# Will this change to a Trainium2 kernel pass its check?

The kernel runs 3 model parts in a row (vitl, musicgen, llama1b) on the 8 cores of one Trainium2 chip. It is written with Tile and Bass and kept as a source tree under src/, which a build step joins into one file. The check builds it, runs it in the instruction-level simulator with the race detector on, and compares the outputs with a reference. The source before the change passes.

## The change

~~~diff
--- a/src/common/exchange.py
+++ b/src/common/exchange.py
@@ -26,6 +26,6 @@
         self._arrives(slot + w.h, inc, out)
     def normed(self, w):
         self.gather_half(4, w, w.yn, w.norm)
-    def result(self, w, out, slot):
-        self.gather_half(slot, w, w.top, out)
+    def result(self, w, rows, out, slot):
+        self.gather_half(slot, w, rows, out)
 
--- a/src/common/mlp.py
+++ b/src/common/mlp.py
@@ -1,13 +1,10 @@
 from src.common.mix import send_tile
 from src.common.ops import group, tile
 def up_half(k, s, w, weight, act):
-    for pair in (0, 1):
-        bank = k.banks.of(w.h, pair, 1)
-        for i in (0, 1):
-            m = 2 * pair + i
-            group(k, s, bank[:, 192 * i : 192 * i + 192], [(weight[:, j, 128 * m : 128 * m + 128], w.hT[:, j, :]) for j in range(8)])
-        for i in (0, 1):
-            act(s, w, 2 * pair + i, bank[:, 192 * i : 192 * i + 192])
+    for m in range(4):
+        bank = k.banks.of(w.h, m // 2, m % 2)[:, 0:192]
+        group(k, s, bank, [(weight[:, j, 128 * m : 128 * m + 128], w.hT[:, j, :]) for j in range(8)])
+        act(s, w, m, bank)
 def down_half(k, s, w, weight):
     for t in (0, 1):
         send_tile(k, s, w, t, [(w.hidT[:, m, tile(t)], weight[:, m, :]) for m in range(4)])
--- a/src/common/owner.py
+++ b/src/common/owner.py
@@ -18,24 +18,22 @@
             if t == 1:
                 s.pe(ins)
     return banks
-def top_part(k, s, w, banks, done):
+def top_part(k, s, top, banks, done):
     nc = k.nc
     for i in (1, 0):
         nc.scalar.wait_ge(*done(i))
-        a = s.act(nc.scalar.activation(out=w.top[:, LR[i]], in_=banks[i], func=F.Copy))
-    s.ends(s.act, w.top)
+        a = s.act(nc.scalar.activation(out=top[:, LR[i]], in_=banks[i], func=F.Copy))
+    s.ends(s.act, top)
     return a
-def own_norm(k, s, w, banks, eps, low, meanwhile):
+def own_norm(k, s, w, out, banks, eps, low):
     nc, m = k.nc, w.moments
     nc.vector.wait_ge(s.pe.sem, s.pe.n)
     stat = s.dve(nc.vector.bn_stats(out=m.raw[0:OWN, 0, :], in_=banks[0]))
     pe, act, dve = s.pe, s.act, s.dve
-    top = top_part(k, s, w, banks, lambda i: (pe.sem, pe.n) if i else (dve.sem, stat))
+    top = top_part(k, s, out, banks, lambda i: (pe.sem, pe.n) if i else (dve.sem, stat))
     nc.vector.wait_ge(act.sem, top - 1)
     s.dve(nc.vector.bn_stats(out=m.raw[0:OWN, 1, :], in_=banks[1]))
     r, b = scales(k, s, m, OWN, eps)
-    if meanwhile is not None:
-        meanwhile(s)
     if w.h:
         nc.scalar.wait_ge(s.pool.sem, b)
         s.act(nc.scalar.activation(out=w.yn[:, LEFT], in_=banks[0], func=F.Identity, bias=m.rs[0:OWN, 1:2], scale=m.rs[0:OWN, 0:1]))
@@ -49,24 +47,23 @@
     s.ends(s.act, w.yn)
     if low:
         nc.vector.wait_ge(act.sem, a)
-        s.dve(nc.vector.tensor_tensor(out=w.low[:, LEFT], in0=banks[0], in1=w.top[:, LEFT], op=A.subtract))
-        s.dve(nc.vector.tensor_tensor(out=w.low[:, RIGHT], in0=banks[1], in1=w.top[:, RIGHT], op=A.subtract))
-def own(k, name, w, residual, eps=None, low=False, meanwhile=None):
+        s.dve(nc.vector.tensor_tensor(out=w.low[:, LEFT], in0=banks[0], in1=out[:, LEFT], op=A.subtract))
+        s.dve(nc.vector.tensor_tensor(out=w.low[:, RIGHT], in0=banks[1], in1=out[:, RIGHT], op=A.subtract))
+def own(k, name, w, residual, eps=None, low=False, out=None):
+    out = w.top if out is None else out
     with k.section(name) as s:
         banks = sum_rows(k, s, w, residual)
         if eps is None:
             pe, n = s.pe, s.pe.n
-            top_part(k, s, w, banks, lambda i: (pe.sem, n))
-            if meanwhile is not None:
-                meanwhile(s)
+            top_part(k, s, out, banks, lambda i: (pe.sem, n))
         else:
-            own_norm(k, s, w, banks, eps, low, meanwhile)
+            own_norm(k, s, w, out, banks, eps, low)
             s.until(s.dve, *w.moments.all())
             s.until(s.pool, *w.moments.all(), k.consts.power)
             s.until(s.act, w.moments.rs)
         for count in (s.act, s.dve):
             s.until(count, k.banks.of(w.h, 0, 0), k.banks.of(w.h, 0, 1))
         s.until(s.pe, *w.recv, k.consts.sel)
-        s.until(s.dve, *([w.low, w.top] if low else []))
-        s.until(s.pe, *k.tensors_of(*(x for pair in residual for x in pair), but=[w.top, w.low] if low else [w.top]))
+        s.until(s.dve, *([w.low, out] if low else []))
+        s.until(s.pe, *k.tensors_of(*(x for pair in residual for x in pair), but=[out, w.low] if low else [out]))
 
--- a/src/musicgen/attn.py
+++ b/src/musicgen/attn.py
@@ -2,11 +2,10 @@
 from src.common.mix import mix_half
 from src.common.project import q_and_k, values
 from src.common.softmax import softmax_half
-def heads(k, p, h, flip=True):
+def heads(k, p, h):
     w = k.half[h]
     with k.section(f"mg_heads{h}") as s:
-        if flip:
-            flip_half(k, s, w)
+        flip_half(k, s, w)
         flipped(k, s, w)
         hT = lambda j: w.hT[:, j, :]
         q_and_k(k, s, w, hT, p.wq, p.wk, p.bias[:, 0:1], p.bias[:, 1:2])
--- a/src/musicgen/cross.py
+++ b/src/musicgen/cross.py
@@ -3,17 +3,19 @@
 from src.common.project import q_and_k
 from src.common.softmax import softmax_half
 from src.musicgen.config import SOURCE
-def rows(k, p, h, flip=True):
-    w, nc = k.half[h], k.nc
-    with k.section(f"mg_cross_rows{h}") as s:
-        if flip:
-            flip_half(k, s, w)
+def query(k, p, h):
+    w = k.half[h]
+    with k.section(f"mg_query{h}") as s:
+        flip_half(k, s, w)
         flipped(k, s, w)
         q_and_k(k, s, w, lambda j: w.hT[:, j, :], p.cq, None, p.cbias[:], None)
-        nc.tensor.wait_ge(s.dve.sem, s.dve.n)
+        s.until(s.pe, p.cq)
+        s.until(s.dve, w.qT, p.cbias, k.banks.of(h, 0, 1))
+def rows(k, p, h):
+    w = k.half[h]
+    with k.section(f"mg_cross_rows{h}") as s:
         softmax_half(k, s, w, lambda t: [(p.kT, SOURCE)])
-        s.until(s.pe, p.cq, p.kT)
-        s.until(s.dve, p.cbias)
+        s.until(s.pe, p.kT)
 def mix(k, p, h):
     w = k.half[h]
     with k.section(f"mg_cross_mix{h}") as s:
--- a/src/musicgen/mlp.py
+++ b/src/musicgen/mlp.py
@@ -1,11 +1,10 @@
 from src.common.flip import flip_half, flipped
 from src.common.mlp import down_half, up_half
 from src.common.ops import F
-def up(k, p, h, flip=True):
+def up(k, p, h):
     w, nc = k.half[h], k.nc
     with k.section(f"mg_up{h}") as s:
-        if flip:
-            flip_half(k, s, w)
+        flip_half(k, s, w)
         flipped(k, s, w)
         def act(s, w, m, bank):
             nc.scalar.wait_ge(s.pe.sem, s.pe.n)
@@ -13,7 +12,7 @@
         up_half(k, s, w, p.up, act)
         s.ends(s.act, w.hidT)
         s.until(s.pe, p.up)
-        s.until(s.act, p.ubias, k.banks.of(h, 0, 1), k.banks.of(h, 1, 1))
+        s.until(s.act, p.ubias, *k.banks.half(h))
 def down(k, p, h):
     w = k.half[h]
     with k.section(f"mg_down{h}") as s:
--- a/src/musicgen/own.py
+++ b/src/musicgen/own.py
@@ -1,11 +1,11 @@
 from src.common.owner import own
 from src.musicgen.config import EPS
-def after_attention(k, p, h, meanwhile=None):
+def after_attention(k, p, h, before):
     w = k.half[h]
-    own(k, f"mg_own{h}", w, [(k.consts.ident[0:24, 0:24], w.top)], EPS, low=True, meanwhile=meanwhile)
-def after_cross(k, p, h, meanwhile=None):
+    own(k, f"mg_own{h}", w, [(k.consts.ident[0:24, 0:24], before)], EPS, low=True)
+def after_cross(k, p, h):
     w, eye = k.half[h], k.consts.ident[0:24, 0:24]
-    own(k, f"mg_own_cross{h}", w, [(eye, w.top), (eye, w.low)], EPS, low=True, meanwhile=meanwhile)
+    own(k, f"mg_own_cross{h}", w, [(eye, w.top), (eye, w.low)], EPS, low=True)
 def result(k, p, h):
     w, eye = k.half[h], k.consts.ident[0:24, 0:24]
     own(k, f"mg_out{h}", w, [(eye, w.top), (eye, w.low)])
--- a/src/musicgen/prepare.py
+++ b/src/musicgen/prepare.py
@@ -21,9 +21,6 @@
     return [([p.wq, p.wk, p.wv], p.vec, "b_a", p.bias, None), ([p.cq], p.vec, "b_c", p.cbias, None)]
 def later_products(p):
     return [([p.up], p.vec, "b_m", p.ubias, None)]
-def heads(k, p):
-    fold.scale(k, "mg_scale_a", [p.wq, p.wk, p.wv], p.vec, "g_a")
-def later(k, p):
-    fold.scale(k, "mg_scale_c", [p.cq], p.vec, "g_c")
-    fold.scale(k, "mg_scale_m", [p.up], p.vec, "g_m")
+def scale(k, p, name, gain):
+    fold.scale(k, f"mg_scale_{name}", [getattr(p, name)], p.vec, gain)
 
--- a/src/schedule.py
+++ b/src/schedule.py
@@ -41,9 +41,8 @@
     first, second = k.half
     x, llama = k.x, l.loads()
     enter(k, v, m, l, llama)
-    for h in (0, 1):
-        vitl_attn.rows(k, v, h)
     for w in k.half:
+        vitl_attn.rows(k, v, w.h)
         vitl_attn.mix(k, v, w.h)
         x.scatter_half(w)
     fold.products(k, "vitl_fold", [vitl_mlp.products(v)], 3)
@@ -56,39 +55,49 @@
         x.normed(w)
     consts.preload(k, F.Sigmoid)
     fold.products(k, "mg_fold", mg_prepare.products(m), 3)
+    k.stream.pump(m.loads()[9:], "mg_load_mlp", behind=[second.norm])
+    vitl_mlp.up(k, v, 0)
+    vitl_mlp.down(k, v, 0)
+    x.scatter_half(first)
     fold.biases(k, "mg_fold_out", mg_prepare.products(m), 3)
-    mg_prepare.source(k, m)
-    k.stream.pump(m.loads()[9:], "mg_load_mlp", behind=[second.norm])
-    for w in k.half:
-        vitl_mlp.up(k, v, w.h)
-        vitl_mlp.down(k, v, w.h)
-        x.scatter_half(w)
-    mg_prepare.heads(k, m)
+    mg_prepare.scale(k, m, "wq", "g_a")
+    vitl_mlp.up(k, v, 1)
+    mg_prepare.scale(k, m, "wk", "g_a")
+    vitl_mlp.down(k, v, 1)
+    x.scatter_half(second)
+    mg_prepare.scale(k, m, "wv", "g_a")
     for w in k.half:
         vitl_own.result(k, v, w.h)
         x.normed(w)
     consts.preload(k, F.Exp)
+    mg_prepare.source(k, m)
+    for w in k.half:
+        x.result(w, v.y[w.h], w.rows, 6)
     k.stream.pump(llama[0:2], "llama_load0", behind=[second.norm])
-    for h in (0, 1):
-        mg_attn.heads(k, m, h)
-        mg_attn.rows(k, m, h)
-    for w in k.half:
-        mg_attn.mix(k, m, w.h)
-        x.scatter_half(w)
-    for w in k.half:
-        x.result(w, w.rows, 6)
+    mg_attn.heads(k, m, 0)
+    mg_attn.rows(k, m, 0)
+    mg_attn.heads(k, m, 1)
+    mg_attn.mix(k, m, 0)
+    x.scatter_half(first)
+    mg_attn.rows(k, m, 1)
     fold.products(k, "mg_fold_m", mg_prepare.later_products(m), 3)
     fold.biases(k, "mg_fold_m_out", mg_prepare.later_products(m), 3)
-    mg_prepare.later(k, m)
+    mg_prepare.scale(k, m, "cq", "g_c")
+    mg_attn.mix(k, m, 1)
+    x.scatter_half(second)
     for w in k.half:
-        mg_own.after_attention(k, m, w.h)
+        mg_own.after_attention(k, m, w.h, v.y[w.h])
         x.normed(w)
     k.stream.pump(llama[2:4], "llama_load2", behind=[second.norm])
-    for h in (0, 1):
-        mg_cross.rows(k, m, h)
-    for w in k.half:
-        mg_cross.mix(k, m, w.h)
-        x.scatter_half(w)
+    mg_cross.query(k, m, 0)
+    mg_cross.rows(k, m, 0)
+    mg_cross.query(k, m, 1)
+    mg_cross.mix(k, m, 0)
+    x.scatter_half(first)
+    mg_cross.rows(k, m, 1)
+    mg_prepare.scale(k, m, "up", "g_m")
+    mg_cross.mix(k, m, 1)
+    x.scatter_half(second)
     store(k, outs[0], 0, first.rows)
     store(k, outs[0], 1, second.rows)
     for w in k.half:
@@ -102,18 +111,18 @@
     mg_mlp.up(k, m, 1)
     l.vec.widen()
     mg_own.result(k, m, 0)
-    x.result(first, first.rows1, 4)
+    x.result(first, first.top, first.rows1, 4)
     mg_mlp.down(k, m, 1)
     x.scatter_half(second)
     consts.preload(k, F.Silu)
+    llama_rows.pick(k, l)
     k.stream.pump(llama[6:12], "llama_load6", behind=[first.rows1])
     llama_rows.flip(k, l)
-    llama_rows.pick(k, l)
     store(k, outs[1], 0, first.rows1)
     llama_rows.scale(k, l)
     llama_gate.gate(k, l)
     mg_own.result(k, m, 1)
-    x.result(second, second.rows1, 4)
+    x.result(second, second.top, second.rows1, 4)
     store(k, outs[1], 1, second.rows1)
     for q in (0, 1):
         llama_down.down(k, l, q)
--- a/src/vitl/mlp.py
+++ b/src/vitl/mlp.py
@@ -10,11 +10,10 @@
         s.dve(k.nc.vector.tensor_scalar(out=p.bgate[:], in0=p.bup[:], scalar1=GATE, scalar2=None, op0=A.mult))
         s.until(s.dve, p.bup, p.bgate)
     fold.scale(k, "vitl_scale", [p.up], p.vec, "g_m")
-def up(k, p, h, flip=True):
+def up(k, p, h):
     w, nc, freed = k.half[h], k.nc, {}
     with k.section(f"vitl_up{h}") as s:
-        if flip:
-            flip_half(k, s, w)
+        flip_half(k, s, w)
         flipped(k, s, w)
         def act(s, w, m, bank):
             gate = p.gate[m % 2]
@@ -22,16 +21,13 @@
             if m >= 2:
                 nc.scalar.wait_ge(s.dve.sem, freed[m - 2])
             n = s.act(nc.scalar.activation(out=gate[:], in_=bank, func=F.Sigmoid, bias=p.bgate[:, m : m + 1], scale=GATE))
-            if m % 2:
-                nc.vector.wait_ge(s.act.sem, n)
-                for i in (m - 1, m):
-                    src = k.banks.of(w.h, m // 2, 1)[:, 192 * (i % 2) : 192 * (i % 2) + 192]
-                    freed[i] = s.dve(nc.vector.scalar_tensor_tensor(out=w.hidT[:, i, :], in0=src, scalar=p.bup[:, i : i + 1], in1=p.gate[i % 2][:], op0=A.add, op1=A.mult))
+            nc.vector.wait_ge(s.act.sem, n)
+            freed[m] = s.dve(nc.vector.scalar_tensor_tensor(out=w.hidT[:, m, :], in0=bank, scalar=p.bup[:, m : m + 1], in1=gate[:], op0=A.add, op1=A.mult))
         up_half(k, s, w, p.up, act)
         s.ends(s.dve, w.hidT)
         s.until(s.pe, p.up)
         s.until(s.act, p.bgate)
-        s.until(s.dve, p.bup, *p.gate, k.banks.of(h, 0, 1), k.banks.of(h, 1, 1))
+        s.until(s.dve, p.bup, *p.gate, *k.banks.half(h))
 def down(k, p, h):
     w = k.half[h]
     with k.section(f"vitl_down{h}") as s:
--- a/src/vitl/own.py
+++ b/src/vitl/own.py
@@ -4,7 +4,7 @@
 def after_attention(k, p, h):
     eye, ones = k.consts.ident[0:24, 0:24], k.consts.ones[:]
     own(k, f"vitl_own{h}", k.half[h], [(eye, p.xown[h]), (ones, p.bo)], EPS, low=True)
-def result(k, p, h, meanwhile=None):
+def result(k, p, h):
     w, eye = k.half[h], k.consts.ident[0:24, 0:24]
-    own(k, f"vitl_out{h}", w, [(eye, w.top), (eye, w.low), (k.consts.ones[:], p.bdown)], NEXT_EPS, meanwhile=meanwhile)
+    own(k, f"vitl_out{h}", w, [(eye, w.top), (eye, w.low), (k.consts.ones[:], p.bdown)], NEXT_EPS, out=p.y[h])
 
--- a/src/vitl/plan.py
+++ b/src/vitl/plan.py
@@ -14,6 +14,7 @@
         self.n = [entry(f"xn{c}", [128, 1024]) for c in range(3)]
         self.hT = entry("xT", [128, 8, 384])
         self.xown = [entry(f"xown{h}", [OWN, 1024]) for h in (0, 1)]
+        self.y = [a.place("vitl_entry", f"vitl_y{h}", [OWN, 1024], BF16, at=2048 * h) for h in (0, 1)]
         self.bo, self.bdown = entry("vitl_bo", [1, 1024]), entry("vitl_bdown", [1, 1024])
         self.gate = [a.place("flipT", f"vitl_gate{t}", [128, 192], F32, at=1536 * t) for t in (0, 1)]
         self.moments = [Moments(k, "vitl_entry", f"mx{c}") for c in range(3)]
~~~

## Review

The diff moves the vitl result rows into a new tensor vitl_y placed in vitl_entry and reorders src/schedule.py. What is the order of sections in the first 80 lines of src/schedule.py before the change?

~~~text
$ cat -n src/schedule.py | sed -n '1,80p'
1	import concourse.bass as bass
2	from concourse import mybir
3	from src.common import consts, fold
4	from src.common.core import Core
5	from src.common.exchange import Exchange
6	from src.common.ops import BF16, F
7	from src.common.stream import Stream
8	from src.common.work import Half
9	from src.llama1b import down as llama_down
10	from src.llama1b import gate as llama_gate
11	from src.llama1b import rows as llama_rows
12	from src.llama1b.plan import Plan as LlamaPlan
13	from src.musicgen import attn as mg_attn
14	from src.musicgen import cross as mg_cross
15	from src.musicgen import mlp as mg_mlp
16	from src.musicgen import own as mg_own
17	from src.musicgen import prepare as mg_prepare
18	from src.musicgen.plan import Plan as MgPlan
19	from src.vitl import attn as vitl_attn
20	from src.vitl import enter as vitl_enter
21	from src.vitl import mlp as vitl_mlp
22	from src.vitl import own as vitl_own
23	from src.vitl.plan import Plan as VitlPlan
24	E = mybir.EngineType
25	def store(k, out, h, rows):
26	    for t in (0, 1):
27	        at = 96 * (2 * h + t)
28	        k.nc.sync.dma_start(out=out[at : at + 96, :], in_=rows[:, t, :])
29	def run(tc, ins, outs):
30	    k = Core(tc, ins, outs)
31	    k.ds = bass.ds
32	    k.stream = Stream(k)
33	    k.half = [Half(k, h) for h in (0, 1)]
34	    k.flipT = [k.arena.place("flipT", f"flipT{t}", [128, 768], BF16) for t in (0, 1)]
35	    v, m, l = VitlPlan(k), MgPlan(k), LlamaPlan(k)
36	    k.x = Exchange(k, [t for w in k.half for t in (*w.recv, w.norm, w.rows, w.rows1)])
37	    with tc.manual_schedule(engines={E.Activation, E.DVE, E.Pool, E.SP}):
38	        stages(k, v, m, l, outs)
39	    k.x.close()
40	def stages(k, v, m, l, outs):
41	    first, second = k.half
42	    x, llama = k.x, l.loads()
43	    enter(k, v, m, l, llama)
44	    for h in (0, 1):
45	        vitl_attn.rows(k, v, h)
46	    for w in k.half:
47	        vitl_attn.mix(k, v, w.h)
48	        x.scatter_half(w)
49	    fold.products(k, "vitl_fold", [vitl_mlp.products(v)], 3)
50	    v.vec.widen()
51	    m.vec.widen()
52	    fold.biases(k, "vitl_fold_out", [vitl_mlp.products(v)], 3)
53	    vitl_mlp.prepare(k, v)
54	    for w in k.half:
55	        vitl_own.after_attention(k, v, w.h)
56	        x.normed(w)
57	    consts.preload(k, F.Sigmoid)
58	    fold.products(k, "mg_fold", mg_prepare.products(m), 3)
59	    fold.biases(k, "mg_fold_out", mg_prepare.products(m), 3)
60	    mg_prepare.source(k, m)
61	    k.stream.pump(m.loads()[9:], "mg_load_mlp", behind=[second.norm])
62	    for w in k.half:
63	        vitl_mlp.up(k, v, w.h)
64	        vitl_mlp.down(k, v, w.h)
65	        x.scatter_half(w)
66	    mg_prepare.heads(k, m)
67	    for w in k.half:
68	        vitl_own.result(k, v, w.h)
69	        x.normed(w)
70	    consts.preload(k, F.Exp)
71	    k.stream.pump(llama[0:2], "llama_load0", behind=[second.norm])
72	    for h in (0, 1):
73	        mg_attn.heads(k, m, h)
74	        mg_attn.rows(k, m, h)
75	    for w in k.half:
76	        mg_attn.mix(k, m, w.h)
77	        x.scatter_half(w)
78	    for w in k.half:
79	        x.result(w, w.rows, 6)
80	    fold.products(k, "mg_fold_m", mg_prepare.later_products(m), 3)
~~~

The diff places vitl_y at offset 2048 times h in vitl_entry. Which tensors does src/vitl/plan.py place in that region, and in what order?

~~~text
$ cat -n src/vitl/plan.py | sed -n '1,60p'
1	from src.common.norm import Moments
2	from src.common.ops import BF16, F32, OWN
3	from src.common.vectors import Columns, Vectors, over_channels
4	class Plan:
5	    def __init__(self, k):
6	        a, ins = k.arena, k.ins
7	        i = self.ins = {n.removeprefix("vitl_"): ins[n] for n in ins if n.startswith("vitl_")}
8	        self.wq, self.wk, self.wv = (a.place(f"vitl_{n}", f"vitl_{n}", [128, 8, 128], BF16) for n in ("wq", "wk", "wv"))
9	        self.wo = a.place("vitl_wo", "vitl_wo", [128, 1024], BF16)
10	        self.up = a.place("vitl_up", "vitl_up", [128, 8, 512], BF16)
11	        self.down = a.place("vitl_down", "vitl_down", [128, 4, 1024], BF16)
12	        entry = lambda name, shape, dtype=BF16: a.place("vitl_entry", name, shape, dtype)
13	        self.x = [entry(f"x{c}", [128, 1024]) for c in range(3)]
14	        self.n = [entry(f"xn{c}", [128, 1024]) for c in range(3)]
15	        self.hT = entry("xT", [128, 8, 384])
16	        self.xown = [entry(f"xown{h}", [OWN, 1024]) for h in (0, 1)]
17	        self.bo, self.bdown = entry("vitl_bo", [1, 1024]), entry("vitl_bdown", [1, 1024])
18	        self.gate = [a.place("flipT", f"vitl_gate{t}", [128, 192], F32, at=1536 * t) for t in (0, 1)]
19	        self.moments = [Moments(k, "vitl_entry", f"mx{c}") for c in range(3)]
20	        c = over_channels
21	        self.first = Vectors(k, "vitl", [("g_a", c(i["g_a"][:])), ("b_a", c(i["b_a"][:]))])
22	        self.vec = Vectors(k, "vitl_m", [("g_m", c(i["g_m"][:])), ("b_m", c(i["b_m"][:]))])
23	        self.cols = Columns(k, "vitl", [(n, i[b][:].unsqueeze(0)) for n, b in (("bq", "b_q"), ("bk", "b_k"), ("bv", "b_v"), ("bup", "b_up"))])
24	        self.bup = a.place("const", "vitl_up_bias", [128, 4], F32)
25	        self.bgate = a.place("const", "vitl_gate_bias", [128, 4], F32)
26	    def loads(self):
27	        i = self.ins
28	        t = lambda n: i[n][:, :].rearrange("(p j) e -> p j e", j=8)
29	        return [(self.wk, t("w_k")), (self.wq, t("w_q")), (self.wv, t("w_v")), (self.wo, i["w_o"][:, :]), (self.up, t("w_up")),
30	                (self.bo, i["b_o"][:].unsqueeze(0)), (self.down, i["w_down"][:, :].rearrange("(m p) e -> p m e", p=128)),
31	                (self.bdown, i["b_down"][:].unsqueeze(0))]
~~~

Which files does src/ hold, so that the lines deciding memory, counts and queues can be found?

~~~text
$ wc -l src/*
    1 src/NAME
    1 src/__init__.py
  206 src/build.py
    1 src/common/__init__.py
   50 src/common/arena.py
   12 src/common/banks.py
   52 src/common/consts.py
   46 src/common/core.py
   30 src/common/exchange.py
   26 src/common/flip.py
   32 src/common/fold.py
   51 src/common/mix.py
   14 src/common/mlp.py
   20 src/common/norm.py
   15 src/common/ops.py
   71 src/common/owner.py
   16 src/common/project.py
   40 src/common/softmax.py
   33 src/common/stream.py
   51 src/common/vectors.py
    7 src/common/warm.py
   22 src/common/work.py
    1 src/llama1b/__init__.py
    3 src/llama1b/config.py
   37 src/llama1b/down.py
   28 src/llama1b/gate.py
   31 src/llama1b/plan.py
   36 src/llama1b/rows.py
   16 src/main.py
    1 src/musicgen/__init__.py
   27 src/musicgen/attn.py
    2 src/musicgen/config.py
   21 src/musicgen/cross.py
   20 src/musicgen/mlp.py
   11 src/musicgen/own.py
   28 src/musicgen/plan.py
   28 src/musicgen/prepare.py
  143 src/schedule.py
    1 src/vitl/__init__.py
   12 src/vitl/attn.py
    2 src/vitl/config.py
   65 src/vitl/enter.py
   38 src/vitl/mlp.py
    9 src/vitl/own.py
   31 src/vitl/plan.py
 1388 total
~~~

The plan lines put x0 first in vitl_entry, so vitl_y0 and vitl_y1 at bytes 0 and 2048 likely share memory with x0 and x1. How does src/common/arena.py bound tensors, and which regions share bytes?

~~~text
$ cat -n src/common/arena.py | sed -n '1,50p'
1	from src.common.ops import BF16, F32
2	SIZE = {BF16: 2, F32: 4}
3	BASE, END = 16512, 229344
4	KB = 1024
5	WEIGHTS = {
6	    "vitl_wq": 2 * KB, "vitl_wk": 2 * KB, "vitl_wv": 2 * KB, "vitl_wo": 2 * KB,
7	    "vitl_up": 8 * KB, "vitl_down": 8 * KB,
8	    "mg_wq": 2 * KB, "mg_wk": 2 * KB, "mg_wv": 2 * KB, "mg_wo": 2 * KB,
9	    "mg_cq": 2 * KB, "mg_ck": 1536, "mg_cv": 1536, "mg_co": 2 * KB,
10	    "mg_up": 8 * KB, "mg_down": 8 * KB,
11	    "llama_gate": 32 * KB, "llama_up": 32 * KB, "llama_down": 32 * KB,
12	}
13	WORK = {
14	    "norm": 4 * 2 * KB,
15	    "hT": 2 * 3 * KB,
16	    "send": 4 * 2 * KB,
17	    "recv": 4 * 2 * KB,
18	    "probs": 4 * 1536,
19	    "flipT": 2 * 1536,
20	    "heads": 3840,
21	    "own": 4 * 2 * KB,
22	    "const": 4 * KB,
23	}
24	def _ends(start, sizes):
25	    out = {}
26	    for name, size in sizes.items():
27	        out[name] = (start, start + size)
28	        start += size
29	    return out, start
30	PLAN, _w = _ends(0, WEIGHTS)
31	_work, _top = _ends(_w, WORK)
32	PLAN |= _work
33	PLAN["vitl_entry"] = PLAN["llama_down"]
34	PLAN["vitl_rows"] = (PLAN["llama_down"][0] + 6 * KB, PLAN["llama_down"][0] + 14 * KB)
35	PLAN["mg_rows"] = (PLAN["mg_wq"][0], PLAN["mg_wo"][1])
36	PLAN["llama_hid"] = (PLAN["vitl_up"][0], PLAN["vitl_down"][1])
37	assert BASE + _top <= END, BASE + _top - END
38	class Arena:
39	    def __init__(self, nc):
40	        self.nc, self.used = nc, {}
41	    def place(self, region, name, shape, dtype, at=None):
42	        lo, hi = PLAN[region]
43	        size = SIZE[dtype]
44	        for n in shape[1:]:
45	            size *= n
46	        if at is None:
47	            at = self.used.get(region, 0)
48	            self.used[region] = at + (size + 31) // 32 * 32
49	        assert lo + at + size <= hi, (region, name, at, size, hi - lo)
50	        return self.nc.alloc_sbuf_tensor_at(name, list(shape), dtype, offset=BASE + lo + at)
~~~

The plan lines show no user of sections and counts. How do k.section, s.until, s.ends and the engine counters work in src/common/core.py?

~~~text
$ cat -n src/common/core.py | sed -n '1,46p'
1	from concourse import mybir
2	from src.common.arena import Arena
3	from src.common.banks import Banks
4	ENGINES = ("pe", "act", "dve", "pool", "sp")
5	SETS = 8
6	class Count:
7	    def __init__(self, sem):
8	        self.sem, self.n = sem, 0
9	    def __call__(self, ins, by=1):
10	        ins.then_inc(self.sem, by)
11	        self.n += by
12	        return self.n
13	class Section:
14	    def __init__(self, core, name):
15	        self.core, self.name, self.done, self.last = core, name, {}, []
16	        turn = core.turn % SETS
17	        core.turn += 1
18	        self.counts = self.pe, self.act, self.dve, self.pool, self.sp = [Count(s) for s in core.sets[turn]]
19	    def __enter__(self):
20	        self.guard = self.core.tc.tile_critical(name=self.name, done=self.done)
21	        self.guard.__enter__()
22	        return self
23	    def ends(self, count, *tensors):
24	        self.done.setdefault((count.sem, count.n), []).extend(t[:] for t in tensors)
25	    def until(self, count, *tensors):
26	        self.last.append((count, tensors))
27	    def rest(self, *tensors):
28	        self.last += [(count, tensors) for count in self.counts]
29	    def __exit__(self, *exc):
30	        for count, tensors in [*self.last, *((count, ()) for count in self.counts)]:
31	            if count.n:
32	                self.done.setdefault((count.sem, count.n), []).extend(t[:] for t in tensors)
33	        return self.guard.__exit__(*exc)
34	class Core:
35	    def __init__(self, tc, ins, outs):
36	        self.tc, self.nc, self.ins, self.outs = tc, tc.nc, ins, outs
37	        self.arena, self.banks = Arena(tc.nc), Banks(tc.nc)
38	        self.sets = [[tc.alloc_semaphore(f"s{i}_{e}") for e in ENGINES] for i in range(SETS)]
39	        self.turn = 0
40	    def section(self, name):
41	        return Section(self, name)
42	    def tensors_of(self, *views, but=()):
43	        found = {v.tensor.name: v.tensor for v in (x[:] for x in views)}
44	        for t in but:
45	            found.pop(t[:].tensor.name, None)
46	        return list(found.values())
~~~

The arena lines put vitl_entry and llama_down at one start, vitl_rows 6 to 14 KB above it. Which llama load fills llama_down, hence could reach vitl_y?

~~~text
$ cat -n src/llama1b/plan.py | sed -n '1,31p'
1	from src.common.ops import BF16, F32
2	from src.common.vectors import Vectors, over_channels
3	from src.llama1b.config import ROWS
4	class Plan:
5	    def __init__(self, k):
6	        a, ins = k.arena, k.ins
7	        self.ins = {n.removeprefix("llama1b_"): ins[n] for n in ins if n.startswith("llama1b_")}
8	        pieces = lambda n, shape: [a.place(f"llama_{n}", f"llama_{n}{i}", shape, BF16, at=8192 * i) for i in range(4)]
9	        self.gate, self.up, self.down = pieces("gate", [128, 4, 1024]), pieces("up", [128, 4, 1024]), pieces("down", [128, 2, 2048])
10	        hid = lambda name, shape, dtype=BF16: a.place("llama_hid", f"l_{name}", shape, dtype)
11	        self.hT = hid("hT", [128, 16, ROWS])
12	        self.hid = hid("hid", [ROWS, 1024])
13	        self.hidT = hid("hidT", [128, 8, ROWS])
14	        self.act = hid("act", [ROWS, 1024], F32)
15	        self.picked = hid("picked", [ROWS, 1024])
16	        self.y = [a.place("probs", f"l_y{q}", [12, 1024], BF16, at=0) if q == 0 else hid("y1", [12, 1024]) for q in (0, 1)]
17	        self.scale = a.place("const", "l_scale", [ROWS, 4], F32)
18	        w = k.half[0]
19	        self.rows, self.send, self.recv, self.all = w.rows1, w.send, w.recv, w.norm
20	        g = self.ins["g_m"]
21	        self.vec = Vectors(k, "llama", [("g0", over_channels(g[0:1024])), ("g1", over_channels(g[1024:2048]))])
22	    def wide(self, name):
23	        w = self.ins[name]
24	        for half in (0, 1):
25	            rows = w[1024 * half : 1024 * half + 1024, :].rearrange("(p j) e -> p j e", j=8)
26	            for q in (0, 4):
27	                yield rows[:, q : q + 4, :]
28	    def loads(self):
29	        rows = self.ins["w_down"][:, :].rearrange("(m p) e -> p m e", p=128)
30	        both = [x for pair in zip(zip(self.gate, self.wide("w_gate")), zip(self.up, self.wide("w_up"))) for x in pair]
31	        return both + [(t, rows[:, 2 * i : 2 * i + 2, :]) for i, t in enumerate(self.down)]
~~~

The diff renames the scale of the musicgen weights and splits it by weight. How does src/common/fold.py order its products, biases and scale, and which banks and vectors do they use?

~~~text
$ cat -n src/common/fold.py | sed -n '1,32p'
1	from src.common.ops import A, group
2	def products(k, name, parts, bank):
3	    bank = k.banks[bank]
4	    with k.section(name) as s:
5	        col = 0
6	        for weights, vec, bias, out, more in parts:
7	            for w in weights:
8	                for m in range(w.shape[2] // 128):
9	                    group(k, s, bank[:, col : col + 1], [(w[:, j, 128 * m : 128 * m + 128], vec.bf16(bias)[:, j : j + 1]) for j in range(8)])
10	                    col += 1
11	            s.until(s.pe, *weights, vec.raw)
12	        s.until(s.pe, bank)
13	def biases(k, name, parts, bank):
14	    nc, bank, col = k.nc, k.banks[bank], 0
15	    with k.section(name) as s:
16	        for weights, vec, bias, out, more in parts:
17	            src = bank[:, col : col + out.shape[1]]
18	            col += out.shape[1]
19	            if more is None:
20	                s.dve(nc.vector.tensor_copy(out=out[:], in_=src))
21	            else:
22	                s.dve(nc.vector.tensor_tensor(out=out[:], in0=src, in1=more, op=A.add))
23	                s.until(s.dve, *k.tensors_of(more))
24	            s.ends(s.dve, out)
25	        s.until(s.dve, bank)
26	def scale(k, name, weights, vec, gain):
27	    with k.section(name) as s:
28	        for w in weights:
29	            for j in range(8):
30	                s.dve(k.nc.vector.tensor_scalar(out=w[:, j, :], in0=w[:, j, :], scalar1=vec[gain][:, j : j + 1], scalar2=None, op0=A.mult))
31	            s.ends(s.dve, w)
32	        s.until(s.dve, vec.wide)
~~~

The diff changes the bank use of up_half to four separate banks. What does src/common/banks.py return for of and half?

~~~text
$ cat -n src/common/banks.py | sed -n '1,12p'
1	from src.common.ops import BF16, F32
2	class Banks:
3	    def __init__(self, nc):
4	        self.t = [nc.alloc_psum_tensor(f"bank{i}", [128, 512], F32) for i in range(8)]
5	    def of(self, half, tile, i):
6	        return self.t[4 * half + 2 * tile + i]
7	    def half(self, half):
8	        return self.t[4 * half : 4 * half + 4]
9	    def __getitem__(self, i):
10	        return self.t[i]
11	def b16(bank):
12	    return bank[:].bitcast(BF16)
~~~

The diff shows flip_half and flipped called in every user. Which banks and queues does src/common/flip.py use?

~~~text
$ cat -n src/common/flip.py | sed -n '1,26p'
1	from src.common.banks import b16
2	from src.common.ops import F, TILE, tile
3	from src.common.warm import FLIP, warm
4	def flip_half(k, s, w):
5	    nc = k.nc
6	    warm(k, s, k.banks.of(w.h, 0, 0), FLIP[w.h])
7	    for t in (0, 1):
8	        bank = b16(k.banks.of(w.h, t, 0))
9	        for j in range(8):
10	            ins = nc.tensor.transpose(bank[:, TILE * j : TILE * j + TILE], w.norm[:, t, j::8], k.consts.ident[0:TILE, 0:TILE])
11	        n = s.pe(ins)
12	        src = bank[:, 0 : 8 * TILE].rearrange("p (j i) -> p j i", i=TILE)
13	        if t == 0:
14	            nc.vector.wait_ge(s.pe.sem, n)
15	            s.dve(nc.vector.tensor_copy(out=w.hT[:, :, tile(t)], in_=src))
16	        else:
17	            nc.scalar.wait_ge(s.pe.sem, n)
18	            s.act(nc.scalar.activation(out=w.hT[:, :, tile(t)], in_=src, func=F.Copy))
19	    s.until(s.pe, w.norm, k.consts.ident)
20	    s.ends(s.dve, w.hT, k.banks.of(w.h, 0, 0))
21	    s.ends(s.act, w.hT, k.banks.of(w.h, 1, 0))
22	def flipped(k, s, w):
23	    if s.act.n:
24	        k.nc.tensor.wait_ge(s.dve.sem, s.dve.n)
25	        k.nc.tensor.wait_ge(s.act.sem, s.act.n)
26	    s.until(s.pe, w.hT)
~~~

Which banks and waits does src/common/mix.py use, now that mixing and rows of the two halves interleave?

~~~text
$ cat -n src/common/mix.py | sed -n '1,51p'
1	from src.common.banks import b16
2	from src.common.ops import A, F, LEFT, RIGHT, TILE, tile
3	from src.common.warm import MIX, warm
4	def mix_half(k, s, w, values, wo, bias):
5	    nc, b = k.nc, w
6	    flipped, mixed = {}, {}
7	    for t in (0, 1):
8	        flipped[t] = flip_rows(k, s, w, t, values(t))
9	    warm(k, s, k.banks.of(w.h, 0, 1), MIX[w.h])
10	    for t in (0, 1):
11	        nc.tensor.wait_ge(*flipped[t])
12	        bank, vs = k.banks.of(w.h, t, 1), values(t)
13	        for head in (0, 1):
14	            r = slice(64 * head, 64 * head + 64)
15	            for i, (v, n) in enumerate(vs):
16	                col = (head * len(vs) + i) * TILE
17	                ins = nc.tensor.matmul(bank[r, 0:TILE], lhsT=v[0:n, r], rhs=k.flipT[t][0:n, col : col + TILE], start=i == 0, stop=i == len(vs) - 1)
18	        m = s.pe(ins)
19	        nc.vector.wait_ge(s.pe.sem, m)
20	        mixed[t] = s.dve(nc.vector.tensor_scalar(out=w.mixT[:, tile(t)], in0=bank[:, 0:TILE], scalar1=bias, scalar2=None, op0=A.add))
21	    for t in (0, 1):
22	        nc.tensor.wait_ge(s.dve.sem, mixed[t])
23	        send_tile(k, s, w, t, [(w.mixT[:, tile(t)], wo[:])])
24	    s.until(s.pe, *b.probs, *k.flipT, w.mixT, wo, k.consts.ident)
25	    s.until(s.dve, *k.tensors_of(bias))
26	def flip_rows(k, s, w, t, vs):
27	    nc, b = k.nc, w
28	    bank, n = b16(k.banks.of(w.h, t, 0)), vs[0][1]
29	    for head in (0, 1):
30	        for i in range(len(vs)):
31	            col = (head * len(vs) + i) * TILE
32	            ins = nc.tensor.transpose(bank[0:n, col : col + TILE], b.probs[t][:, head, n * i : n * i + n], k.consts.ident[0:TILE, 0:TILE])
33	    p, cols = s.pe(ins), 2 * len(vs) * TILE
34	    if t == 0:
35	        nc.scalar.wait_ge(s.pe.sem, p)
36	        return s.act.sem, s.act(nc.scalar.activation(out=k.flipT[t][0:n, 0:cols], in_=bank[0:n, 0:cols], func=F.Copy))
37	    nc.vector.wait_ge(s.pe.sem, p)
38	    return s.dve.sem, s.dve(nc.vector.tensor_copy(out=k.flipT[t][0:n, 0:cols], in_=bank[0:n, 0:cols]))
39	def send_tile(k, s, w, t, pairs):
40	    nc = k.nc
41	    left, right = k.banks.of(w.h, t, 0), k.banks.of(w.h, t, 1)
42	    for bank, cols in ((left, LEFT), (right, RIGHT)):
43	        for i, (lhsT, rhs) in enumerate(pairs):
44	            ins = nc.tensor.matmul(bank[0:TILE, :], lhsT=lhsT, rhs=rhs[:, cols], start=i == 0, stop=i == len(pairs) - 1)
45	        n = s.pe(ins)
46	    nc.scalar.wait_ge(s.pe.sem, n - 1)
47	    s.act(nc.scalar.activation(out=w.send[t][:, LEFT], in_=left[0:TILE, :], func=F.Copy))
48	    nc.vector.wait_ge(s.pe.sem, n)
49	    s.dve(nc.vector.tensor_copy(out=w.send[t][:, RIGHT], in_=right[0:TILE, :]))
50	    s.ends(s.act, w.send[t], left)
51	    s.ends(s.dve, w.send[t], right)
~~~

The fold and bank lines open a new hazard: mg_fold leaves four columns in bank 3, which vitl up and down of half 0 now use before mg_fold_out. Where do mem, memT, ck and cv of the later source lie?

~~~text
$ cat -n src/musicgen/plan.py | sed -n '1,28p'
1	from src.common.ops import BF16, F32
2	from src.common.vectors import Vectors, over_channels
3	class Plan:
4	    def __init__(self, k):
5	        a, ins = k.arena, k.ins
6	        self.ins = {n.removeprefix("musicgen_"): ins[n] for n in ins if n.startswith("musicgen_")}
7	        self.wq, self.wk, self.wv, self.cq = (a.place(f"mg_{n}", f"mg_{n}", [128, 8, 128], BF16) for n in ("wq", "wk", "wv", "cq"))
8	        self.ck, self.cv = (a.place(f"mg_{n}", f"mg_{n}", [128, 6, 128], BF16) for n in ("ck", "cv"))
9	        self.wo, self.co = (a.place(f"mg_{n}", f"mg_{n}", [128, 1024], BF16) for n in ("wo", "co"))
10	        self.up = a.place("mg_up", "mg_up", [128, 8, 512], BF16)
11	        self.down = a.place("mg_down", "mg_down", [128, 4, 1024], BF16)
12	        self.mem = a.place("vitl_entry", "mem", [128, 768], BF16)
13	        self.memT = a.place("vitl_entry", "memT", [128, 6, 128], BF16)
14	        self.kT = a.place("heads", "mem_kT", [128, 128], BF16)
15	        self.v = a.place("heads", "mem_v", [128, 128], BF16)
16	        self.bias = a.place("const", "mg_bias", [128, 3], F32)
17	        self.cbias = a.place("const", "mg_cbias", [128, 1], F32)
18	        self.ubias = a.place("const", "mg_ubias", [128, 4], F32)
19	        self.zero = a.place("const", "mg_zero", [128, 1], F32)
20	        names = ("g_a", "b_a", "g_c", "b_c", "g_m", "b_m")
21	        self.vec = Vectors(k, "mg", [(n, over_channels(self.ins[n][:])) for n in names])
22	    def loads(self):
23	        i = self.ins
24	        t = lambda n, j=8: i[n][:, :].rearrange("(p j) e -> p j e", j=j)
25	        return [(self.mem, i["mem"][:, :]), (self.ck, t("w_ck", 6)), (self.cv, t("w_cv", 6)),
26	                (self.wq, t("w_q")), (self.wk, t("w_k")), (self.wv, t("w_v")), (self.wo, i["w_o"][:, :]),
27	                (self.cq, t("w_cq")), (self.co, i["w_co"][:, :]),
28	                (self.up, t("w_up")), (self.down, i["w_down"][:, :].rearrange("(m p) e -> p m e", p=128))]
~~~

The plan lines place mem in vitl_entry after the vitl tensors, outside bytes 0 to 4096 of vitl_y. The fold lines show biases copying bank 3 columns on DVE. Which columns does vitl up read in src/vitl/mlp.py, and what are its section ends?

~~~text
$ cat -n src/vitl/mlp.py | sed -n '1,38p'
1	from src.common.flip import flip_half, flipped
2	from src.common import fold
3	from src.common.mlp import down_half, up_half
4	from src.common.ops import A, F
5	from src.vitl.config import GATE
6	def products(p):
7	    return [p.up], p.vec, "b_m", p.bup, p.cols["bup"]
8	def prepare(k, p):
9	    with k.section("vitl_gate_bias") as s:
10	        s.dve(k.nc.vector.tensor_scalar(out=p.bgate[:], in0=p.bup[:], scalar1=GATE, scalar2=None, op0=A.mult))
11	        s.until(s.dve, p.bup, p.bgate)
12	    fold.scale(k, "vitl_scale", [p.up], p.vec, "g_m")
13	def up(k, p, h, flip=True):
14	    w, nc, freed = k.half[h], k.nc, {}
15	    with k.section(f"vitl_up{h}") as s:
16	        if flip:
17	            flip_half(k, s, w)
18	        flipped(k, s, w)
19	        def act(s, w, m, bank):
20	            gate = p.gate[m % 2]
21	            nc.scalar.wait_ge(s.pe.sem, s.pe.n)
22	            if m >= 2:
23	                nc.scalar.wait_ge(s.dve.sem, freed[m - 2])
24	            n = s.act(nc.scalar.activation(out=gate[:], in_=bank, func=F.Sigmoid, bias=p.bgate[:, m : m + 1], scale=GATE))
25	            if m % 2:
26	                nc.vector.wait_ge(s.act.sem, n)
27	                for i in (m - 1, m):
28	                    src = k.banks.of(w.h, m // 2, 1)[:, 192 * (i % 2) : 192 * (i % 2) + 192]
29	                    freed[i] = s.dve(nc.vector.scalar_tensor_tensor(out=w.hidT[:, i, :], in0=src, scalar=p.bup[:, i : i + 1], in1=p.gate[i % 2][:], op0=A.add, op1=A.mult))
30	        up_half(k, s, w, p.up, act)
31	        s.ends(s.dve, w.hidT)
32	        s.until(s.pe, p.up)
33	        s.until(s.act, p.bgate)
34	        s.until(s.dve, p.bup, *p.gate, k.banks.of(h, 0, 1), k.banks.of(h, 1, 1))
35	def down(k, p, h):
36	    w = k.half[h]
37	    with k.section(f"vitl_down{h}") as s:
38	        down_half(k, s, w, p.down)
~~~

The vitl up lines show DVE reading each bank and the section end giving bank 3. What is left is whether the overwritten bank 3 columns decide the result of the changed kernel.

## Verdict

1. The change moves mg_fold_out behind vitl up, down and scatter of half 0, while mg_fold stays ahead of them. It also spreads up_half over four banks, adds vitl_y, and splits the scales and the cross query.
2. Before, src/schedule.py lines 58 and 59 were adjacent. fold.products left the folded biases of wq, wk, wv and cq in columns 0 to 3 of banks[3], and fold.biases copied them to mg_bias and mg_cbias.
3. Now vitl up 0 comes between. banks.of(0, 1, 1) is 4*0 + 2*1 + 1 = 3, so up_half with m = 3 writes columns 0 to 191 of bank 3. Then send_tile with t = 1 writes 96 rows of it. Section ends order these accesses, so no race follows; the DVE copy takes MLP sums as biases. q, k and the cross query are then wrong, and so is whatever else uses the third column of mg_bias. This fires.
4. vitl_y takes bytes 0 to 4096 of vitl_entry, over x0 and x1. vitl_rows starts at 6 KB, mem lies behind the vitl tensors, and llama_down loads come last: closed by arena.py and the plans.
5. Banks 0 and 2 in up_half follow the waits of flipped; gate reuse waits on freed[m - 2]: closed.
6. Open: the tolerance. It weighs less than step 3.

Forecast: wrong values.

## The check

~~~text
tile_stack_vitl_musicgen_llama1b.py: 38 modules, 1213 lines
Relative error of output 0 in the simulator: 3.859e-03
Relative error of output 1 in the simulator: 7.490e-01
Relative error of output 2 in the simulator: 7.593e-01
E   AssertionError: relative error 7.489710e-01 > 2e-2 in output 1
E   assert 0.7489710437097482 < 0.02
1 failed
~~~

## Finding the cause

Output 0 holds with 3.859e-03, while output 1 misses with 7.490e-01 and output 2 with 7.593e-01, so musicgen is wrong and vitl is not. Does copying the folded biases out of bank 3 directly after mg_fold bring outputs 1 and 2 under 2e-2?

The message names relative error 7.489710e-01 in output 1, the musicgen result; output 2 follows from it, output 0 is right. In src/schedule.py, mg_fold (fold.products) puts the folded biases of wq, wk, wv and cq into columns 0 to 3 of banks[3]. The change put vitl_mlp.up, vitl_mlp.down and the scatter of half 0 between it and mg_fold_out (fold.biases). Bank 3 is banks.of(0, 1, 1): up_half writes it for m = 3, columns 0 to 191, and send_tile writes it again for t = 1. Only afterwards does DVE copy columns 0 to 3 into mg_bias and mg_cbias, so the musicgen attention and cross query add MLP sums as biases. The moved mg_fold_out line set it off; section ends order these accesses, so no race is reported.

~~~diff
--- a/src/schedule.py
+++ b/src/schedule.py
@@ -55,11 +55,11 @@
         x.normed(w)
     consts.preload(k, F.Sigmoid)
     fold.products(k, "mg_fold", mg_prepare.products(m), 3)
+    fold.biases(k, "mg_fold_out", mg_prepare.products(m), 3)
     k.stream.pump(m.loads()[9:], "mg_load_mlp", behind=[second.norm])
     vitl_mlp.up(k, v, 0)
     vitl_mlp.down(k, v, 0)
     x.scatter_half(first)
-    fold.biases(k, "mg_fold_out", mg_prepare.products(m), 3)
     mg_prepare.scale(k, m, "wq", "g_a")
     vitl_mlp.up(k, v, 1)
     mg_prepare.scale(k, m, "wk", "g_a")
~~~

The kernel likely passes. mg_fold_out reads bank 3 before vitl up 0 can write it, output 0 should stay near 3.9e-03, and outputs 1 and 2 should fall below 2e-2. The remaining risk is a second fault in musicgen that the wrong biases have hidden so far.

~~~text
tile_stack_vitl_musicgen_llama1b.py: 38 modules, 1213 lines
Relative error of output 0 in the simulator: 3.859e-03
Relative error of output 1 in the simulator: 5.946e-03
Relative error of output 2 in the simulator: 6.979e-03
1 passed
~~~

The fix was run again with one part left out at a time (lines of the changed kernel):
- src/schedule.py:58: needed; without it: E   concourse.bass_interp.WorkerFailure: Worker process crashed during simulation: 1 (exit code 1), 2 (exit code 1), 3 (exit code 1), 4 (exit code 1), 5 (exit code 1), 7 (exit code 1), 8 (exit code 1)
- src/schedule.py:62: needed; without it: E   AssertionError: relative error 7.489710e-01 > 2e-2 in output 1

## Why

In src/schedule.py, fold.products for mg_fold leaves the folded biases of wq, wk, wv and cq in columns 0 to 3 of bank 3. The change moved the copy, mg_fold_out, behind vitl up and down of half 0. Bank 3 is banks.of(0, 1, 1), which up_half writes for m = 3 and send_tile for t = 1, so mg_bias and mg_cbias received MLP sums. Outputs 1 and 2 missed; output 0 held at 3.859e-03. With mg_fold_out directly behind mg_fold the check passed; with the late mg_fold_out kept as well, output 1 missed again by 7.489710e-01. The runs do not separate the write of up_half from that of send_tile. Here musicgen's output held when mg_fold_out ran only before vitl up and down of half 0, and missed when an mg_fold_out ran after them.

Read before the verdict: src/schedule.py:1-80, src/vitl/plan.py:1-60, src/common/arena.py:1-50, src/common/core.py:1-46, src/llama1b/plan.py:1-31, src/common/fold.py:1-32, src/common/banks.py:1-12, src/common/flip.py:1-26, src/common/mix.py:1-51, src/musicgen/plan.py:1-28, src/vitl/mlp.py:1-38.
